# Will this change to a Trainium2 kernel pass its check?

The kernel runs 3 model parts in a row (sana, mpt1b, qwenmoe) on the 8 cores of one Trainium2 chip. It is written with Tile and Bass and kept as a source tree under src/, which a build step joins into one file. The check builds it, runs it in the instruction-level simulator with the race detector on, and compares the outputs with a reference. The source before the change passes.

## The change

~~~diff
--- a/src/common/consts.py
+++ b/src/common/consts.py
@@ -34,7 +34,7 @@
         pairs.append((rows[at + full:at + full + 1, 0:rest], vec[full * P:][None, :]))
         spots.append((name, at, full + 1))
         at += full + 1
-    kit.stream.load(rows, [], pairs)
+    kit.stream.load(rows, pairs, queue=kit.nc.scalar)
     cols = kit.mem.place("block_cols", [P, at], F32)
     for name, first, n in spots:
         kit.live[name] = cols[:, first:first + n]
--- a/src/mpt1b/loads.py
+++ b/src/mpt1b/loads.py
@@ -10,15 +10,15 @@
     live, ins = kit.live, kit.ins
     live["wqkv_m"] = w = kit.mem.place("wqkv_m", [P, 3, cfg.STEPS, cfg.OWN], BF16)
     kit.stream.load(w, [(w[:, j].rearrange("p (c j) n -> p c (j n)", j=2), pairs_of(ins[f"mpt1b_w_{x}"])) for j, x in enumerate("qkv")])
-def projection(kit):
+def projection(kit, after):
     kit.live["wo_m"] = wo = kit.mem.place("wo_m", [P, cfg.STEPS, cfg.OWN], BF16)
-    kit.stream.load(wo, [(wo[:], steps_of(kit.ins["mpt1b_w_o"]))])
-def mlp_up(kit, after):
+    kit.stream.load(wo, [(wo[:], steps_of(kit.ins["mpt1b_w_o"]))], after=after)
+def mlp_up(kit):
     kit.live["wup_m"] = {}
     src = pairs_of(kit.ins["mpt1b_w_up"])
     for c in range(0, 8, 2):
         up = kit.mem.place("wup_m", [P, 4, cfg.HIDDEN], BF16)
-        kit.stream.load(up, [(up[:].rearrange("p (c j) n -> p c (j n)", j=2), src[:, c:c + 2, :])], after=after, short=True)
+        kit.stream.load(up, [(up[:].rearrange("p (c j) n -> p c (j n)", j=2), src[:, c:c + 2, :])], short=True)
         kit.live["wup_m"] |= {2 * c + s: up[:, s, :] for s in range(4)}
 def mlp_down(kit):
     kit.live["wdn_m"] = {}
--- a/src/mpt1b/order.py
+++ b/src/mpt1b/order.py
@@ -35,18 +35,20 @@
         mlp.normalize(kit, 1)
         mlp.statistics(kit, 2)
         mlp.normalize(kit, 2)
-def products(kit, shared, load, send, later):
+def products(kit, shared, send, later, fill):
     live, mem = kit.live, kit.mem
     live |= {"hid_m": {}, "hidT_m": {}}
     live["recv_m"] = {i: mem.place("recv_m", [P, 8, cfg.OWN], BF16) for i in range(cfg.TILES)}
     live["y1"] = kit.nc.dram_tensor("y1_all", [cfg.TILES * P, cfg.WIDTH], BF16)
     with kit.exchange.block("out", [*(x[:] for x in live["recv_m"].values()), live["y1"][:, :], *shared], 11):
-        load(kit, mlp.up(kit, 0, 0))
+        mlp.up(kit, 0, 0)
         mlp.up(kit, 0, 1)
         mlp.turn(kit, 0, 0)
         mlp.up(kit, 1, 0)
         mlp.turn(kit, 0, 1)
+        fill(kit, range(0, 4))
         mlp.down(kit, 0)
+        fill(kit, range(4, 8))
         mlp.up(kit, 1, 1)
         mlp.turn(kit, 1, 0)
         send(kit, 0)
--- a/src/qwenmoe/loads.py
+++ b/src/qwenmoe/loads.py
@@ -3,13 +3,13 @@
 from src.qwenmoe import config as cfg
 def columns(ins):
     return [("g_a_q", ins["qwenmoe_g_a"], cfg.STEPS)]
-def projections(kit, after):
+def projections(kit):
     live, mem, ins = kit.live, kit.mem, kit.ins
     live["wqkv_q"] = w = mem.place("wqkv_q", [P, 3, cfg.STEPS, cfg.OWN], BF16)
     live["brow_q"] = b = mem.place("brow_q", [1, 3 * cfg.OWN], BF16)
     live["turn_q"] = t = mem.place("turn_q", [cfg.SEQS, 2, 64], BF16)
     n = cfg.OWN
-    kit.stream.load(w, [(w[:, j], ins[f"qwenmoe_w_{x}"].rearrange("(p t) n -> p t n", p=P)) for j, x in enumerate("qkv")], after=after)
+    kit.stream.load(w, [(w[:, j], ins[f"qwenmoe_w_{x}"].rearrange("(p t) n -> p t n", p=P)) for j, x in enumerate("qkv")])
     kit.stream.load(b, [], [(b[:, j * n:(j + 1) * n], ins[f"qwenmoe_b_{x}"][None, :]) for j, x in enumerate("qkv")])
     kit.stream.load(t, [], [(t[:, j, :], ins[f"qwenmoe_{x}"][:, :].to_broadcast([cfg.SEQS, 64])) for j, x in enumerate(("cos", "sin"))])
     live["diag_q"] = d = mem.place("diag_q", [P, cfg.PAIRS, cfg.PAIRS], BF16)
--- a/src/qwenmoe/plan.py
+++ b/src/qwenmoe/plan.py
@@ -1,6 +1,6 @@
 SPANS = {
     "wqkv_q": ("outer", 0, 24576, 1), "diag_q": ("outer", 24576, 2048, 1), "brow_q": ("outer", 26624, 1536, 1), "turn_q": ("outer", 28160, 256, 1),
-    "v_q": ("proj", 0, 8192, 2), "kT_q": ("acts", 36864, 16448, 1), "k_q": ("early", 0, 8192, 2), "wo_q": ("up", 0, 8192, 1),
+    "v_q": ("proj", 0, 8192, 2), "kT_q": ("acts", 36864, 16448, 1), "k_q": ("proj", 0, 8192, 2), "wo_q": ("up", 0, 8192, 1),
     "parts_q": ("proj", 28672, 4096, 1), "x_q": ("acts", 8192, 4096, 1), "pick": ("const", 1504, 32, 1),
     "h_q": ("turn", 0, 4096, 1), "y2_q": ("turn", 4096, 4096, 1), "hT_q": ("turn", 8192, 512, 1), "vrow_q": ("turn", 8704, 512, 1),
     "turned_q": ("turn", 9216, 1024, 1), "turn_a": ("turn", 10240, 1024, 1), "turn_b": ("turn", 11264, 1024, 1),
--- a/src/sana/loads.py
+++ b/src/sana/loads.py
@@ -20,6 +20,8 @@
         kit.live[name] = cols[:, k, :]
     kit.stream.load(raw, [], pairs)
     return lambda: kit.nc.vector.tensor_copy(out=cols[:], in_=raw[:])
+def begin(kit):
+    kit.live |= {"x": {}, "wkv": {}, "wq": {}}
 def row_load(kit, i, queue=None):
     kit.live["x"][i] = x = kit.mem.place("x_s", [P, cfg.WIDTH], BF16)
     kit.stream.load(x, [(x[:], kit.ins["sana_x"][i * P:(i + 1) * P, :])], queue=queue)
@@ -33,10 +35,6 @@
     if last:
         out += [(dst[0:64, b - a, :], w[b * P:cfg.WIDTH, cols]), (dst[64:65, b - a, :], bias[None, cols])]
     return out
-def first_rows(kit):
-    kit.live |= {"x": {}, "wkv": {}, "wq": {}}
-    row_load(kit, 0, kit.nc.scalar)
-    row_load(kit, 1, kit.nc.scalar)
 def keys_values(kit):
     live, mem = kit.live, kit.mem
     for c, chunk in enumerate(CHUNKS):
--- a/src/sana/order.py
+++ b/src/sana/order.py
@@ -2,9 +2,11 @@
 from src.common.kit import ACT, BF16, F32, P
 from src.sana import config as cfg, heads, ln_in, loads, mlp
 def first_half(kit, next_load):
-    loads.first_rows(kit)
+    loads.begin(kit)
+    loads.row_load(kit, 0, kit.nc.scalar)
     consts.identity(kit)
     turn_columns = consts.block_columns(kit, loads.first_columns(kit.ins))
+    loads.row_load(kit, 1, kit.nc.scalar)
     loads.keys_values(kit)
     consts.build(kit)
     evac.load_table(kit, ACT.Gelu_apprx_tanh)
@@ -12,21 +14,22 @@
     heads.begin(kit)
     ln_in.stats(kit, 0, range(5))
     ln_in.finish(kit, 0)
-    turn_columns()
     for i in range(cfg.TILES):
         more = i + 1 < cfg.TILES
         if more:
             ln_in.stats(kit, i + 1, range(0, 2))
         ln_in.apply(kit, i)
+        if i == 0:
+            turn_columns()
         ln_in.turn(kit, i)
         if more:
             ln_in.stats(kit, i + 1, range(2, 5))
             ln_in.finish(kit, i + 1)
-        if i == 0:
+        if i == 1:
             loads.queries(kit)
+        if i == 2:
             loads.residuals(kit)
             loads.mix_share(kit)
-        if i == 1:
             own_columns = loads.own_columns(kit, ("g_m", "b_m"))
             loads.row_share(kit, "wup", "sana_w_mup", "sana_b_mup")
             loads.row_share(kit, "wdn", "sana_w_mdown", "sana_b_mdown")
@@ -43,7 +46,7 @@
     live["stat"] = {i: mem.place("stat_all", [P, 8, 6], F32) for i in cfg.ORDER}
     mlp.add_ones(kit, live["h2_all"])
     return [live["mix_all"][:], live["h2_all"][:], *(x[:] for x in live["stat"].values())]
-def mixes(kit, fill):
+def mixes(kit):
     a, b, c, d = cfg.ORDER
     heads.keys_values_out(kit, cfg.TILES - 1)
     with kit.exchange.block("mix", buffers(kit), 12):
@@ -57,12 +60,11 @@
             (heads.mix, b), (heads.turn_queries, c), (heads.queries, d), (heads.send_mix, b),
             (heads.mix, c), (heads.turn_queries, d), (heads.send_mix, c), (heads.mix, d), (heads.send_mix, d),
             (mlp.project, a), (mlp.project, b), (mlp.statistics, a), (mlp.project, c), (mlp.normalize, a), (mlp.statistics, b),
-            (fill[0], range(0, 2)),
-            (mlp.project, d), (mlp.normalize, b), (mlp.up, a), (mlp.statistics, c), (mlp.normalize, c), (fill[0], range(2, 4)),
+            (mlp.project, d), (mlp.normalize, b), (mlp.up, a), (mlp.statistics, c), (mlp.normalize, c),
             (mlp.up, b), (mlp.statistics, d), (mlp.normalize, d),
         ):
             stage(kit, i)
-def products(kit, next_shared, next_rows, fill):
+def products(kit, next_shared, next_rows):
     live, mem = kit.live, kit.mem
     live["hid_all"] = hid = mem.place("hidall_s", [P, cfg.TILES, cfg.STEPS, P], BF16)
     a, b, c, d = cfg.ORDER
@@ -73,7 +75,7 @@
             (mlp.down_start, a), (mlp.up_out, d), (mlp.down, a),
             (mlp.down_start, b), (mlp.down, b), (next_rows[0], a),
             (mlp.down_start, c), (mlp.down, c), (next_rows[1], a), (next_rows[0], b),
-            (mlp.down_start, d), (mlp.down, d), (next_rows[1], b), (next_rows[0], c), (fill[0], range(4, 8)), (next_rows[1], c),
+            (mlp.down_start, d), (mlp.down, d), (next_rows[1], b), (next_rows[0], c), (next_rows[1], c),
         ):
             stage(kit, i)
 
--- a/src/schedule.py
+++ b/src/schedule.py
@@ -9,29 +9,25 @@
     with kit.tc.manual_schedule(engines=ENGINES):
         stages(kit)
 def stages(kit):
-    sana.first_half(kit, early_weights)
+    sana.first_half(kit, mpt_loads.attention)
     columns = consts.columns(kit, mpt_loads.columns(kit.ins) + qwen_loads.columns(kit.ins)), mpt_loads.slopes(kit)
+    sana.mixes(kit)
     for finish in columns:
         finish()
-    keys = (qwen_loads.turn_keys,)
-    qwen_loads.cached(kit, "k")
-    sana.mixes(kit, keys)
-    sana.products(kit, mpt_attention.begin(kit), (mpt_attention.statistics, mpt_attention.normalize), keys)
-    mpt_loads.mlp_up(kit, kit.live["turned"])
+    sana.products(kit, mpt_attention.begin(kit), (mpt_attention.statistics, mpt_attention.normalize))
+    mpt_loads.projection(kit, kit.live["turned"])
+    mpt_loads.mlp_up(kit)
     mpt_loads.mlp_down(kit)
     mpt.attention(kit)
     shared = qwen.begin(kit)
     kit.live["y0"] = y0 = kit.nc.dram_tensor("y0_all", [sana_config.ROWS, sana_config.WIDTH], BF16)
-    mpt.products(kit, [*shared, y0[:, :]], qwen_weights, send_y0, [qwen.ln_in, qwen.qkv, first_output, qwen.attend, qwen.project])
-def early_weights(kit):
-    mpt_loads.attention(kit)
-    mpt_loads.projection(kit)
-def qwen_weights(kit, after):
-    qwen_loads.projections(kit, after)
-    qwen_loads.cached(kit, "v")
+    qwen_loads.cached(kit, "k")
+    qwen_loads.projections(kit)
+    mpt.products(kit, [*shared, y0[:, :]], send_y0, [qwen.ln_in, qwen.qkv, first_output, qwen.attend, qwen.project], qwen_loads.turn_keys)
 def send_y0(kit, i):
     sana_mlp.send_y0(kit, i)
 def first_output(kit):
+    qwen_loads.cached(kit, "v")
     qwen_loads.output(kit)
     for i in range(sana_config.TILES):
         sana_mlp.store(kit, i)
~~~

## Review

The diff moves the block_columns row load in src/common/consts.py from the second list of kit.stream.load to the first, on the scalar queue. Which file defines the stream's load, and which calls pass it queue, after or short?

~~~text
$ grep -rnE 'def load\(|stream\.load\(|class .*Stream|stream =|def place|def cached|def turn_keys' src
src/mpt1b/loads.py:12:    kit.stream.load(w, [(w[:, j].rearrange("p (c j) n -> p c (j n)", j=2), pairs_of(ins[f"mpt1b_w_{x}"])) for j, x in enumerate("qkv")])
src/mpt1b/loads.py:15:    kit.stream.load(wo, [(wo[:], steps_of(kit.ins["mpt1b_w_o"]))])
src/mpt1b/loads.py:21:        kit.stream.load(up, [(up[:].rearrange("p (c j) n -> p c (j n)", j=2), src[:, c:c + 2, :])], after=after, short=True)
src/mpt1b/loads.py:28:        kit.stream.load(down, [(down[:], src[:, s:s + 2, :])], short=True)
src/mpt1b/loads.py:32:    kit.stream.load(raw, [], [(raw[:], kit.ins["mpt1b_slope"][None, :].to_broadcast([P, cfg.HEADS]))])
src/qwenmoe/loads.py:12:    kit.stream.load(w, [(w[:, j], ins[f"qwenmoe_w_{x}"].rearrange("(p t) n -> p t n", p=P)) for j, x in enumerate("qkv")], after=after)
src/qwenmoe/loads.py:13:    kit.stream.load(b, [], [(b[:, j * n:(j + 1) * n], ins[f"qwenmoe_b_{x}"][None, :]) for j, x in enumerate("qkv")])
src/qwenmoe/loads.py:14:    kit.stream.load(t, [], [(t[:, j, :], ins[f"qwenmoe_{x}"][:, :].to_broadcast([cfg.SEQS, 64])) for j, x in enumerate(("cos", "sin"))])
src/qwenmoe/loads.py:17:def cached(kit, name):
src/qwenmoe/loads.py:22:        kit.stream.load(tile, [(tile[:].rearrange("p b t e -> p b (t e)"), src[:, h].rearrange("b (p t) e -> p b (t e)", t=2))])
src/qwenmoe/loads.py:24:def turn_keys(kit, groups):
src/qwenmoe/loads.py:35:    kit.stream.load(wo, [(wo[:], kit.ins["qwenmoe_w_o"].rearrange("(h p) n -> p h n", p=P))])
src/sana/loads.py:21:    kit.stream.load(raw, [], pairs)
src/sana/loads.py:25:    kit.stream.load(x, [(x[:], kit.ins["sana_x"][i * P:(i + 1) * P, :])], queue=queue)
src/sana/loads.py:45:        kit.stream.load(both, k + v)
src/sana/loads.py:52:        kit.stream.load(wq, head_loads(kit, wq[:], "q", chunk))
src/sana/loads.py:61:    kit.stream.load(xres, sp, pool)
src/sana/loads.py:63:    kit.stream.load(bo, sp, pool)
src/sana/loads.py:77:    kit.stream.load(wo, *parts)
src/sana/loads.py:85:    kit.stream.load(dst, *parts)
src/common/kit.py:14:        self.stream = Stream(tc)
src/common/arena.py:45:    def place(self, name, shape, dtype):
src/common/stream.py:4:class Stream:
src/common/stream.py:9:    def load(self, tile, pairs, pool=(), queue=None, after=None, short=False):
src/common/consts.py:25:    kit.stream.load(raw, [], pairs)
src/common/consts.py:37:    kit.stream.load(rows, [], pairs)
src/build.py:158:def load(name):
src/build.py:181:    def place(name):
~~~

The stream's load is src/common/stream.py:9; of the printed calls, src/sana/loads.py:25 passes a queue, src/mpt1b/loads.py:21 and src/qwenmoe/loads.py:12 pass after, and src/mpt1b/loads.py:21 and 28 pass short. What semaphores, counts and waits does load attach to the two lists, and what does after guard?

~~~text
$ cat -n src/common/stream.py | sed -n '1,60p'
1	from concourse import mybir
2	RING, POOL_RING = 14, 6
3	SHORT = 1024
4	class Stream:
5	    def __init__(self, tc):
6	        self.tc, self.nc, self.turn, self.pool_turn = tc, tc.nc, 0, 0
7	        self.ring = [tc.alloc_semaphore(f"stream{i}") for i in range(RING)]
8	        self.pool_ring = [tc.alloc_semaphore(f"pool_stream{i}") for i in range(POOL_RING)]
9	    def load(self, tile, pairs, pool=(), queue=None, after=None, short=False):
10	        if short:
11	            pairs = [(dst[:, s], src[:, s]) for dst, src in pairs for s in range(dst.shape[1])]
12	        done = {}
13	        if pairs:
14	            sem = self.ring[self.turn % RING]
15	            self.turn += 1
16	            done[sem, 16 * len(pairs)] = [tile]
17	        if pool:
18	            pool_sem = self.pool_ring[self.pool_turn % POOL_RING]
19	            self.pool_turn += 1
20	            done[pool_sem, 16 * len(pool)] = [tile]
21	        with self.tc.tile_critical(name="load", done=done):
22	            if after is not None:
23	                info = mybir.DependencyInfo(mybir.DependencyClass.Sync, mybir.DependencyReason.DATA)
24	                self.tc.add_manual_dep(self.tc.active_crit_inst, after.ins.name, info, reason="load policy")
25	            for dst, src in pairs:
26	                more = {"max_dma_last_dim": SHORT} if short else {}
27	                (queue or self.nc.sync).dma_start(out=dst, in_=src, **more).then_inc(sem, 16)
28	            for dst, src in pool:
29	                with self.nc.allow_non_contiguous_dma("vectors of a few hundred values"):
30	                    self.nc.gpsimd.dma_start(out=dst, in_=src).then_inc(pool_sem, 16)
~~~

Each load with a non-empty first list takes the next of 14 ring semaphores by turn (stream.py:14-15), counts 16 per pair, and after adds one manual dependence on the critical block; only the pool list runs under allow_non_contiguous_dma (line 29). In the hunk of consts.py, what do rows and its pairs look like, and which earlier writer of rows precedes the load?

~~~text
$ cat -n src/common/consts.py | sed -n '1,75p'
1	from concourse.masks import make_identity
2	from src.common import transpose
3	from src.common.kit import ALU, BF16, F32, P
4	def identity(kit):
5	    kit.live["ident"] = ident = kit.mem.place("ident", [P, P], BF16)
6	    make_identity(kit.nc, ident[:])
7	    kit.live["power"] = power = kit.mem.place("power", [P, 1], F32)
8	    kit.nc.gpsimd.memset(power[:], -0.5)
9	def build(kit):
10	    nc, live = kit.nc, kit.live
11	    live["ones"] = ones = kit.mem.place("ones", [P, P], BF16)
12	    nc.gpsimd.memset(ones[:], 1.0)
13	    live["mask"] = mask = kit.mem.place("mask", [P, P], BF16)
14	    nc.gpsimd.memset(mask[:], 0.0)
15	    for b in range(4):
16	        nc.gpsimd.memset(mask[32 * b:32 * b + 32, 32 * b:32 * b + 32], 1.0)
17	def columns(kit, vectors):
18	    width = sum(n for _, _, n in vectors)
19	    raw, cols = kit.mem.place("cols_raw", [P, width], BF16), kit.mem.place("cols", [P, width], F32)
20	    pairs, at = [], 0
21	    for name, vec, n in vectors:
22	        pairs.append((raw[:, at:at + n], vec.rearrange("(p n) -> p n", n=n)))
23	        kit.live[name] = cols[:, at:at + n]
24	        at += n
25	    kit.stream.load(raw, [], pairs)
26	    return lambda: kit.nc.vector.tensor_copy(out=cols[:], in_=raw[:])
27	def block_columns(kit, vectors):
28	    rows = kit.mem.place("rows", [P, P], BF16)
29	    kit.nc.gpsimd.memset(rows[:], 0.0)
30	    pairs, spots, at = [], [], 0
31	    for name, vec in vectors:
32	        full, rest = vec.shape[0] // P, vec.shape[0] % P
33	        pairs.append((rows[at:at + full, :], vec[0:full * P].rearrange("(r c) -> r c", c=P)))
34	        pairs.append((rows[at + full:at + full + 1, 0:rest], vec[full * P:][None, :]))
35	        spots.append((name, at, full + 1))
36	        at += full + 1
37	    kit.stream.load(rows, [], pairs)
38	    cols = kit.mem.place("block_cols", [P, at], F32)
39	    for name, first, n in spots:
40	        kit.live[name] = cols[:, first:first + n]
41	    def turn():
42	        bank = transpose.blocks(kit, [rows[:]])
43	        kit.nc.vector.tensor_copy(out=cols[:], in_=bank[:, 0, 0:at])
44	    return turn
~~~

Those lines showed one earlier writer, the gpsimd memset of rows (consts.py:29), and contiguous row slices of a vector (33-34); the sole reader in the file is turn (42). The diff also moves k_q onto region proj and delays the columns copies. Which tiles does each plan place at which offsets and sizes?

~~~text
$ grep -rnE '": \("|SPANS|REGIONS' src
src/mpt1b/plan.py:1:SPANS = {
src/mpt1b/plan.py:2:    "wqkv_m": ("proj", 0, 24576, 1), "wo_m": ("proj", 24576, 8192, 1), "wdn_m": ("early", 0, 8192, 4), "wup_m": ("up", 0, 8192, 4),
src/mpt1b/plan.py:3:    "slope": ("const", 1440, 8, 1), "slope_raw": ("const", 1472, 4, 1),
src/mpt1b/plan.py:4:    "kT_m": ("outer", 10112, 1536, 1), "v_m": ("outer", 11648, 1536, 1), "qk_m": ("outer", 13184, 1024, 2),
src/mpt1b/plan.py:5:    "qT_m": ("outer", 15232, 512, 2), "mixed_m": ("outer", 16256, 512, 2),
src/mpt1b/plan.py:6:    "s_m": ("outer", 20224, 1536, 2), "soft_e": ("outer", 23296, 768, 2), "soft_p": ("outer", 24832, 768, 2), "pT_m": ("outer", 26368, 768, 2),
src/mpt1b/plan.py:7:    "gap": ("outer", 27904, 1536, 1),
src/mpt1b/plan.py:8:    "hT_m": ("early", 18432, 12288, 1), "mixall_m": ("acts", 0, 12288, 1), "h2all_m": ("acts", 12288, 12288, 1), "alibi": ("acts", 55296, 3072, 1),
src/mpt1b/plan.py:9:    "hid_m": ("acts", 24576, 2048, 2), "hidT_m": ("acts", 28672, 2048, 3), "part_m": ("acts", 0, 4096, 2), "recv_m": ("proj", 16384, 4096, 3),
src/main.py:19:        schedule.run(Kit(ctx, tc, ins, outs, sana_plan.SPANS, mpt_plan.SPANS, qwen_plan.SPANS))
src/qwenmoe/plan.py:1:SPANS = {
src/qwenmoe/plan.py:2:    "wqkv_q": ("outer", 0, 24576, 1), "diag_q": ("outer", 24576, 2048, 1), "brow_q": ("outer", 26624, 1536, 1), "turn_q": ("outer", 28160, 256, 1),
src/qwenmoe/plan.py:3:    "v_q": ("proj", 0, 8192, 2), "kT_q": ("acts", 36864, 16448, 1), "k_q": ("early", 0, 8192, 2), "wo_q": ("up", 0, 8192, 1),
src/qwenmoe/plan.py:4:    "parts_q": ("proj", 28672, 4096, 1), "x_q": ("acts", 8192, 4096, 1), "pick": ("const", 1504, 32, 1),
src/qwenmoe/plan.py:5:    "h_q": ("turn", 0, 4096, 1), "y2_q": ("turn", 4096, 4096, 1), "hT_q": ("turn", 8192, 512, 1), "vrow_q": ("turn", 8704, 512, 1),
src/qwenmoe/plan.py:6:    "turned_q": ("turn", 9216, 1024, 1), "turn_a": ("turn", 10240, 1024, 1), "turn_b": ("turn", 11264, 1024, 1),
src/qwenmoe/plan.py:7:    "vT_q": ("turn", 12288, 128, 1), "pT_q": ("turn", 12416, 128, 1), "own_q": ("turn", 12544, 64, 1), "new_q": ("turn", 12608, 128, 1),
src/qwenmoe/plan.py:8:    "mixT_q": ("const", 1600, 64, 1), "qe_q": ("turn", 8192, 514, 1), "qp_q": ("turn", 8736, 514, 1), "part_q": ("turn", 0, 4096, 1),
src/sana/plan.py:1:SPANS = {
src/sana/plan.py:2:    "wo_s": ("outer", 0, 10080, 1), "wup_s": ("outer", 10112, 10080, 1), "wdn_s": ("outer", 20224, 10080, 1),
src/sana/plan.py:3:    "wkv_s": ("early", 0, 6912, 3), "wq_s": ("early", 20736, 3456, 3), "h2all_s": ("up", 0, 18432, 1),
src/sana/plan.py:4:    "x_s": ("acts", 0, 4480, 4), "mixall_s": ("acts", 0, 18432, 1),
src/sana/plan.py:5:    "hT_s": ("acts", 18432, 18432, 1), "hidall_s": ("acts", 18432, 18432, 1),
src/sana/plan.py:6:    "k_s": ("acts", 36864, 2304, 1), "v_s": ("acts", 39168, 2304, 1), "xres_s": ("acts", 41472, 2240, 1), "bo_s": ("acts", 43712, 576, 1),
src/sana/plan.py:7:    "state_s": ("acts", 44288, 832, 1), "q_s": ("acts", 45120, 576, 3), "qT_s": ("acts", 46848, 768, 3), "mixed_s": ("acts", 49152, 576, 3),
src/sana/plan.py:8:    "own_raw": ("small", 1952, 32, 1), "own_cols": ("const", 1536, 32, 1), "hid": ("turn", 4032, 576, 3), "den_s": ("turn", 5760, 64, 3), "xb_s": ("turn", 8192, 4480, 1),
src/common/arena.py:16:    "ident": ("const", 0, 256, 1), "mask": ("const", 256, 256, 1), "ones": ("const", 512, 256, 1), "rows": ("const", 768, 256, 1),
src/common/arena.py:17:    "block_cols": ("const", 1024, 160, 1), "cols": ("const", 1184, 160, 1), "cols_raw": ("small", 1600, 96, 1), "spare": ("const", 1408, 4, 1), "power": ("const", 1376, 4, 1),
src/common/arena.py:18:    "stats": ("small", 1696, 128, 2), "mv": ("small", 256, 32, 4), "rstd": ("small", 384, 32, 4), "spread": ("small", 512, 32, 4),
src/common/arena.py:19:    "stat_own": ("small", 640, 32, 4), "stat_all": ("rows", 6784, 192, 7),
src/common/arena.py:20:    "soft_top": ("small", 1344, 32, 2), "soft_sum": ("small", 1408, 32, 2), "soft_inv": ("small", 1472, 32, 2), "soft_kept": ("small", 1536, 32, 2),
src/common/arena.py:21:    "x1": ("rows", 0, 1120, 4), "y0": ("rows", 4480, 576, 4),
src/common/arena.py:22:    "turned": ("turn", 0, 768, 3), "normal": ("turn", 2304, 576, 3),
~~~

The plans showed k_q at early 0 to 16384; the diff moves it onto proj 0 to 16384, where wqkv_m (proj 0 to 24576) and v_q (proj 0 to 16384) also lie. Following the hunks of src/sana/order.py: what stands around turn_columns, the moved loads and next_rows?

~~~text
$ cat -n src/sana/order.py | sed -n '1,80p'
1	from src.common import consts, evac
2	from src.common.kit import ACT, BF16, F32, P
3	from src.sana import config as cfg, heads, ln_in, loads, mlp
4	def first_half(kit, next_load):
5	    loads.first_rows(kit)
6	    consts.identity(kit)
7	    turn_columns = consts.block_columns(kit, loads.first_columns(kit.ins))
8	    loads.keys_values(kit)
9	    consts.build(kit)
10	    evac.load_table(kit, ACT.Gelu_apprx_tanh)
11	    ln_in.begin(kit)
12	    heads.begin(kit)
13	    ln_in.stats(kit, 0, range(5))
14	    ln_in.finish(kit, 0)
15	    turn_columns()
16	    for i in range(cfg.TILES):
17	        more = i + 1 < cfg.TILES
18	        if more:
19	            ln_in.stats(kit, i + 1, range(0, 2))
20	        ln_in.apply(kit, i)
21	        ln_in.turn(kit, i)
22	        if more:
23	            ln_in.stats(kit, i + 1, range(2, 5))
24	            ln_in.finish(kit, i + 1)
25	        if i == 0:
26	            loads.queries(kit)
27	            loads.residuals(kit)
28	            loads.mix_share(kit)
29	        if i == 1:
30	            own_columns = loads.own_columns(kit, ("g_m", "b_m"))
31	            loads.row_share(kit, "wup", "sana_w_mup", "sana_b_mup")
32	            loads.row_share(kit, "wdn", "sana_w_mdown", "sana_b_mdown")
33	            next_load(kit)
34	        if i > 0:
35	            heads.keys_values_out(kit, i - 1)
36	        heads.keys_values(kit, i)
37	    own_columns()
38	def buffers(kit):
39	    live, mem = kit.live, kit.mem
40	    live |= {"x1": {}, "hid": {}, "ln2": {}, "y0_own": {}}
41	    live["mix_all"] = mem.place("mixall_s", [P, cfg.TILES, cfg.STEPS, P], BF16)
42	    live["h2_all"] = mem.place("h2all_s", [P, cfg.TILES, cfg.STEPS, P], BF16)
43	    live["stat"] = {i: mem.place("stat_all", [P, 8, 6], F32) for i in cfg.ORDER}
44	    mlp.add_ones(kit, live["h2_all"])
45	    return [live["mix_all"][:], live["h2_all"][:], *(x[:] for x in live["stat"].values())]
46	def mixes(kit, fill):
47	    a, b, c, d = cfg.ORDER
48	    heads.keys_values_out(kit, cfg.TILES - 1)
49	    with kit.exchange.block("mix", buffers(kit), 12):
50	        heads.queries(kit, a)
51	        heads.states(kit)
52	        heads.turn_queries(kit, a)
53	        heads.queries(kit, b)
54	        mlp.residual(kit)
55	        for stage, i in (
56	            (heads.mix, a), (heads.turn_queries, b), (heads.queries, c), (heads.send_mix, a),
57	            (heads.mix, b), (heads.turn_queries, c), (heads.queries, d), (heads.send_mix, b),
58	            (heads.mix, c), (heads.turn_queries, d), (heads.send_mix, c), (heads.mix, d), (heads.send_mix, d),
59	            (mlp.project, a), (mlp.project, b), (mlp.statistics, a), (mlp.project, c), (mlp.normalize, a), (mlp.statistics, b),
60	            (fill[0], range(0, 2)),
61	            (mlp.project, d), (mlp.normalize, b), (mlp.up, a), (mlp.statistics, c), (mlp.normalize, c), (fill[0], range(2, 4)),
62	            (mlp.up, b), (mlp.statistics, d), (mlp.normalize, d),
63	        ):
64	            stage(kit, i)
65	def products(kit, next_shared, next_rows, fill):
66	    live, mem = kit.live, kit.mem
67	    live["hid_all"] = hid = mem.place("hidall_s", [P, cfg.TILES, cfg.STEPS, P], BF16)
68	    a, b, c, d = cfg.ORDER
69	    with kit.exchange.block("hid", [hid[:], *next_shared], 10):
70	        mlp.add_ones(kit, hid)
71	        for stage, i in (
72	            (mlp.up_out, a), (mlp.up, c), (mlp.up_out, b), (mlp.up, d), (mlp.up_out, c),
73	            (mlp.down_start, a), (mlp.up_out, d), (mlp.down, a),
74	            (mlp.down_start, b), (mlp.down, b), (next_rows[0], a),
75	            (mlp.down_start, c), (mlp.down, c), (next_rows[1], a), (next_rows[0], b),
76	            (mlp.down_start, d), (mlp.down, d), (next_rows[1], b), (next_rows[0], c), (fill[0], range(4, 8)), (next_rows[1], c),
77	        ):
78	            stage(kit, i)
~~~

With k_q moved by the diff, spans overlap: k_q with wqkv_m and v_q on proj, so that v_q and k_q are no longer apart. Following mem.place to src/common/arena.py: where does a placement put a tile's bytes?

~~~text
$ cat -n src/common/arena.py | sed -n '1,75p'
1	from concourse import mybir
2	BYTES = {mybir.dt.float32: 4, mybir.dt.bfloat16: 2, mybir.dt.int32: 4}
3	TOTAL = 212858
4	SIZES = (
5	    ("const", 2048),
6	    ("small", 2048),
7	    ("outer", 30336),
8	    ("proj", 32896),
9	    ("up", 32768),
10	    ("early", 32768),
11	    ("acts", 58368),
12	    ("rows", 8128),
13	    ("turn", 12736),
14	)
15	COMMON = {
16	    "ident": ("const", 0, 256, 1), "mask": ("const", 256, 256, 1), "ones": ("const", 512, 256, 1), "rows": ("const", 768, 256, 1),
17	    "block_cols": ("const", 1024, 160, 1), "cols": ("const", 1184, 160, 1), "cols_raw": ("small", 1600, 96, 1), "spare": ("const", 1408, 4, 1), "power": ("const", 1376, 4, 1),
18	    "stats": ("small", 1696, 128, 2), "mv": ("small", 256, 32, 4), "rstd": ("small", 384, 32, 4), "spread": ("small", 512, 32, 4),
19	    "stat_own": ("small", 640, 32, 4), "stat_all": ("rows", 6784, 192, 7),
20	    "soft_top": ("small", 1344, 32, 2), "soft_sum": ("small", 1408, 32, 2), "soft_inv": ("small", 1472, 32, 2), "soft_kept": ("small", 1536, 32, 2),
21	    "x1": ("rows", 0, 1120, 4), "y0": ("rows", 4480, 576, 4),
22	    "turned": ("turn", 0, 768, 3), "normal": ("turn", 2304, 576, 3),
23	}
24	BANK = 2048
25	BANKS = {
26	    "k": (0, 2), "v": (2, 2), "q": (0, 2), "nd": (2, 2),
27	    "mm": (0, 4), "tr": (4, 4),
28	    "ab": (0, 2), "c": (2, 1), "pv": (3, 1), "s": (4, 2), "tr2": (6, 2),
29	    "one": (4, 2), "keys": (6, 2),
30	}
31	class Arena:
32	    def __init__(self, ctx, tc, *plans):
33	        first, at = {}, 0
34	        for name, size in SIZES:
35	            first[name], at = at, at + size
36	        assert at <= TOTAL, at
37	        limit = dict(SIZES)
38	        self.spans = {}
39	        for plan in (COMMON, *plans):
40	            for name, (region, offset, size, slots) in plan.items():
41	                assert name not in self.spans and offset + (-(-size // 32) * 32) * slots <= limit[region], name
42	                self.spans[name] = (first[region] + offset, size, slots)
43	        self.pool = ctx.enter_context(tc.sbuf_pool(name="arena", bufs=1))
44	        self.psum = ctx.enter_context(tc.psum_pool(name="banks", bufs=1))
45	    def place(self, name, shape, dtype):
46	        at, size, slots = self.spans[name]
47	        need = BYTES[dtype]
48	        for n in shape[1:]:
49	            need *= n
50	        assert need <= size, (name, need, size)
51	        return self.pool.tile(list(shape), dtype, name=name, tag=name, offset=at, bufs=slots)
52	    def bank(self, kind, shape, dtype=mybir.dt.float32):
53	        first, slots = BANKS[kind]
54	        whole = self.psum.tile([128, BANK // BYTES[dtype]], dtype, name=kind, tag=kind, offset=first * BANK, bufs=slots)
55	        return shaped(whole, shape)
56	def shaped(whole, shape):
57	    n = 1
58	    for x in shape[1:]:
59	        n *= x
60	    part = whole[:shape[0], 0:n]
61	    return part if len(shape) == 2 else part.rearrange("p (a b) -> p a b", b=shape[2])
~~~

Arena tiles are Tile tiles at fixed offsets (arena.py:45-51); order.py showed fill between next_rows[0] and next_rows[1] of tile c. Hazards: A, k_q over wqkv_m or v_q on proj; B, keys banks (6,2) beside mpt banks; C, after=live["turned"] naming a later or stale instruction; D, ring semaphores shared by sync and scalar; E, late columns copy. Where are turned and the banks set?

~~~text
$ grep -rnE '"turned"|\.bank\("|live\["keys"\]|k_q|v_q"|kT_q|"cols"|transpose\.blocks' src
src/mpt1b/mlp.py:6:    bank = mem.bank("one", [P, cfg.OWN])
src/mpt1b/mlp.py:22:    bank = kit.mem.bank("mm", [P, 512])
src/mpt1b/mlp.py:30:    out = transpose.blocks(kit, [hid[:, b * P:(b + 1) * P] for b in range(4 * half, 4 * half + 4)], "tr2")
src/mpt1b/mlp.py:36:        bank = mem.bank("mm", [P, 512])
src/mpt1b/mlp.py:43:    bank = mem.bank("one", [P, cfg.OWN])
src/mpt1b/attention.py:33:        live["ab_m"][i] = mem.bank("ab", [P, 2 * N]), mem.bank("c", [P, N])
src/mpt1b/attention.py:45:    bank = transpose.blocks(kit, [live["qk_m"][i][:, b * P:(b + 1) * P] for b in range(4)], "tr2")
src/mpt1b/attention.py:53:        bank = mem.bank("s", [P, n])
src/mpt1b/attention.py:61:    out = mem.bank("pv", [P, cfg.HEADS, P])
src/mpt1b/attention.py:64:        turned = transpose.blocks(kit, [p[:, b * P:(b + 1) * P] for b in range(i + 1)], "tr2")
src/qwenmoe/plan.py:2:    "wqkv_q": ("outer", 0, 24576, 1), "diag_q": ("outer", 24576, 2048, 1), "brow_q": ("outer", 26624, 1536, 1), "turn_q": ("outer", 28160, 256, 1),
src/qwenmoe/plan.py:3:    "v_q": ("proj", 0, 8192, 2), "kT_q": ("acts", 36864, 16448, 1), "k_q": ("early", 0, 8192, 2), "wo_q": ("up", 0, 8192, 1),
src/qwenmoe/attention.py:13:        bank = transpose.blocks(kit, [h[:, s::cfg.STEPS] for s in range(first, first + 8)], "tr2")
src/qwenmoe/attention.py:19:    hT, w, bias, one = live["hT_q"], live["wqkv_q"], live["brow_q"], live["ones"][0:1, 0:b]
src/qwenmoe/attention.py:20:    qk, v = mem.bank("mm", [P, 2 * n])[:b], mem.bank("mm", [P, n])[:b]
src/qwenmoe/attention.py:30:    bank = transpose.blocks(kit, blocks, "tr2")
src/qwenmoe/attention.py:33:    evac.copy(kit, pairs(live["kT_q"][:, :, cfg.PAST]), bank[:, 2:4, 0:b], "act")
src/qwenmoe/attention.py:51:    s = mem.bank("mm", [P, cfg.PAST + 1])[:n]
src/qwenmoe/attention.py:52:    matmul.add_up(nc, s, [(live["diag_q"][:, j, :], live["kT_q"][:, j, :]) for j in range(n)])
src/qwenmoe/attention.py:54:    bank = transpose.blocks(kit, [p[:, t * P:(t + 1) * P] for t in (0, 1)], "tr2")
src/qwenmoe/attention.py:59:    spread = mem.bank("mm", [P, n])
src/qwenmoe/attention.py:61:    mix = mem.bank("mm", [P, n])
src/qwenmoe/attention.py:63:        matmul.add_up(nc, mix[:, j:j + 1], [(live["v_q"][j][:, t, :], pT[:, t, j:j + 1]) for t in (0, 1)])
src/qwenmoe/attention.py:73:        bank = mem.bank("mm", [P, 512])
src/qwenmoe/attention.py:81:        bank = mem.bank("mm", [P, 512])
src/qwenmoe/loads.py:8:    live["wqkv_q"] = w = mem.place("wqkv_q", [P, 3, cfg.STEPS, cfg.OWN], BF16)
src/qwenmoe/loads.py:26:        kit.live["kT_q"] = kit.mem.place("kT_q", [P, cfg.PAIRS, cfg.PAST + 1], BF16)
src/qwenmoe/loads.py:27:    keys, kT = kit.live["k_q"], kit.live["kT_q"]
src/qwenmoe/loads.py:29:        bank = transpose.blocks(kit, [keys[j][:, t, :] for j in range(4 * g, 4 * g + 4) for t in (0, 1)], "keys")
src/sana/mlp.py:11:    bank = mem.bank("mm", [P, cfg.OWN])
src/sana/mlp.py:22:        kit.live[key] = kit.mem.bank("mm", [P, cfg.OWN])
src/sana/ln_in.py:20:        bank = transpose.blocks(kit, [h[:, s * P:min((s + 1) * P, cfg.WIDTH)] for s in steps])
src/sana/heads.py:19:    bk, bv = mem.bank("k", [P, cfg.WIN]), mem.bank("v", [P, cfg.WIN])
src/sana/heads.py:33:        bank = mem.bank("tr", [P, P + 1])
src/sana/heads.py:41:    bank = mem.bank("q", [P, cfg.WIN])
src/sana/heads.py:48:    bank = transpose.blocks(kit, [live["q"][i][:, at:at + n] for at, n in BLOCKS])
src/sana/heads.py:54:    bank = mem.bank("nd", [P, 3, WIDE])
src/schedule.py:20:    mpt_loads.mlp_up(kit, kit.live["turned"])
src/common/arena.py:17:    "block_cols": ("const", 1024, 160, 1), "cols": ("const", 1184, 160, 1), "cols_raw": ("small", 1600, 96, 1), "spare": ("const", 1408, 4, 1), "power": ("const", 1376, 4, 1),
src/common/arena.py:22:    "turned": ("turn", 0, 768, 3), "normal": ("turn", 2304, 576, 3),
(45 lines in all)
~~~

The keys banks (6,2) overlap tr2 (6,2), tr (4,4); mpt's one and qwen's mm lie lower; the grep gave only 40 of 45 lines and no setter of turned, so hazard C stays open. Following src/qwenmoe/loads.py:26-29: how does cached place k_q and v_q, and which readers release k_q?

~~~text
$ cat -n src/qwenmoe/loads.py | sed -n '1,50p'
1	from src.common import evac, transpose
2	from src.common.kit import BF16, P
3	from src.qwenmoe import config as cfg
4	def columns(ins):
5	    return [("g_a_q", ins["qwenmoe_g_a"], cfg.STEPS)]
6	def projections(kit, after):
7	    live, mem, ins = kit.live, kit.mem, kit.ins
8	    live["wqkv_q"] = w = mem.place("wqkv_q", [P, 3, cfg.STEPS, cfg.OWN], BF16)
9	    live["brow_q"] = b = mem.place("brow_q", [1, 3 * cfg.OWN], BF16)
10	    live["turn_q"] = t = mem.place("turn_q", [cfg.SEQS, 2, 64], BF16)
11	    n = cfg.OWN
12	    kit.stream.load(w, [(w[:, j], ins[f"qwenmoe_w_{x}"].rearrange("(p t) n -> p t n", p=P)) for j, x in enumerate("qkv")], after=after)
13	    kit.stream.load(b, [], [(b[:, j * n:(j + 1) * n], ins[f"qwenmoe_b_{x}"][None, :]) for j, x in enumerate("qkv")])
14	    kit.stream.load(t, [], [(t[:, j, :], ins[f"qwenmoe_{x}"][:, :].to_broadcast([cfg.SEQS, 64])) for j, x in enumerate(("cos", "sin"))])
15	    live["diag_q"] = d = mem.place("diag_q", [P, cfg.PAIRS, cfg.PAIRS], BF16)
16	    kit.nc.gpsimd.memset(d[:], 0.0)
17	def cached(kit, name):
18	    live, src = kit.live, kit.ins[f"qwenmoe_{name}_past"]
19	    live[f"{name}_q"] = {}
20	    for h in range(cfg.HEADS):
21	        tile = kit.mem.place(f"{name}_q", [P, cfg.SEQS, 2, P], BF16)
22	        kit.stream.load(tile, [(tile[:].rearrange("p b t e -> p b (t e)"), src[:, h].rearrange("b (p t) e -> p b (t e)", t=2))])
23	        live[f"{name}_q"] |= {h * cfg.SEQS + b: tile[:, b] for b in range(cfg.SEQS)}
24	def turn_keys(kit, groups):
25	    if groups[0] == 0:
26	        kit.live["kT_q"] = kit.mem.place("kT_q", [P, cfg.PAIRS, cfg.PAST + 1], BF16)
27	    keys, kT = kit.live["k_q"], kit.live["kT_q"]
28	    for g in groups:
29	        bank = transpose.blocks(kit, [keys[j][:, t, :] for j in range(4 * g, 4 * g + 4) for t in (0, 1)], "keys")
30	        evac.copy(kit, kT[:, 4 * g:4 * g + 4, 0:cfg.PAST].rearrange("p j (t s) -> p j t s", t=2),
31	                  bank[:].rearrange("p (j t) s -> p j t s", t=2), "act" if g % 2 else "dve")
32	def output(kit):
33	    live, mem = kit.live, kit.mem
34	    live["wo_q"] = wo = mem.place("wo_q", [P, cfg.HEADS, cfg.WIDTH], BF16)
35	    kit.stream.load(wo, [(wo[:], kit.ins["qwenmoe_w_o"].rearrange("(h p) n -> p h n", p=P))])
~~~

Hazard C needs the setter of turned, and hazard B needs the banks held by mpt. Following mpt_attention.begin, statistics and normalize from src/schedule.py to src/mpt1b/attention.py: which buffers are shared there, and which use cols?

~~~text
$ cat -n src/mpt1b/attention.py | sed -n '1,80p'
1	from src.common import evac, matmul, norm, rows, softmax, transpose
2	from src.common.kit import ALU, BF16, F32, P
3	from src.mpt1b import config as cfg
4	N = cfg.OWN
5	def biases(kit):
6	    nc, mem, live = kit.nc, kit.mem, kit.live
7	    n = cfg.TILES * P
8	    gap = mem.place("gap", [P, n], F32)
9	    nc.gpsimd.iota(gap[:], pattern=[[-1, n]], base=n - P, channel_multiplier=1, allow_small_or_imprecise_dtypes=True)
10	    live["alibi"] = alibi = mem.place("alibi", [P, cfg.HEADS, n], F32)
11	    for h in range(cfg.HEADS):
12	        nc.vector.tensor_scalar(alibi[:, h, :], gap[:], live["slope"][:, h:h + 1], None, op0=ALU.mult)
13	        nc.gpsimd.affine_select(out=alibi[:, h, :], in_=alibi[:, h, :], pattern=[[-1, n]], compare_op=ALU.is_ge,
14	                                fill=cfg.MASKED, base=n - P, channel_multiplier=1)
15	def begin(kit):
16	    live, mem = kit.live, kit.mem
17	    live["hT_m"] = hT = mem.place("hT_m", [P, cfg.TILES, cfg.STEPS, P], BF16)
18	    live["stat_y0"] = {i + cfg.FIRST: mem.place("stat_all", [P, 8, 6], F32) for i in range(cfg.TILES)}
19	    live["kT_m"] = mem.place("kT_m", [P, cfg.HEADS, cfg.TILES * P], BF16)
20	    live["v_m"] = mem.place("v_m", [P, cfg.TILES, N], BF16)
21	    live |= {"qk_m": {}, "qT_m": {}, "p_m": {}, "ab_m": {}, "ln1_m": {}}
22	    return [hT[:], *(x[:] for x in live["stat_y0"].values())]
23	def statistics(kit, row_tile):
24	    kit.live["ln1_m"][row_tile] = norm.finish(kit, kit.live["stat_y0"][row_tile][:], cfg.EPS)
25	def normalize(kit, row_tile):
26	    live = kit.live
27	    h = rows.normalized(kit, live["y0_own"][row_tile][:, 0:N], live["ln1_m"][row_tile])
28	    rows.turn_and_send(kit, h[:], live["hT_m"][:, row_tile - cfg.FIRST], "tr2", live["g_a_m"], pairs=True)
29	def qkv(kit, i, part=range(cfg.STEPS)):
30	    live, mem, nc = kit.live, kit.mem, kit.nc
31	    hT, w = live["hT_m"], live["wqkv_m"]
32	    if part[0] == 0:
33	        live["ab_m"][i] = mem.bank("ab", [P, 2 * N]), mem.bank("c", [P, N])
34	    ab, c = live["ab_m"][i]
35	    for s in part:
36	        edge = dict(start=s == 0, stop=s == cfg.STEPS - 1)
37	        nc.tensor.matmul(ab[:], lhsT=hT[:, i, s, :], rhs=w[:, 0:2, s, :], **edge)
38	        nc.tensor.matmul(c[:], lhsT=hT[:, i, s, :], rhs=w[:, 2, s, :], **edge)
39	    if part[-1] == cfg.STEPS - 1:
40	        live["qk_m"][i] = qk = mem.place("qk_m", [P, 2 * N], BF16)
41	        evac.copy(kit, qk[:], ab[:], "dve")
42	        evac.copy(kit, live["v_m"][:, i, :], c[:], "act")
43	def turn_qk(kit, i):
44	    live = kit.live
45	    bank = transpose.blocks(kit, [live["qk_m"][i][:, b * P:(b + 1) * P] for b in range(4)], "tr2")
46	    live["qT_m"][i] = qT = kit.mem.place("qT_m", [P, cfg.HEADS, P], BF16)
47	    evac.copy(kit, qT[:], bank[:, 0:2, :], "act")
48	    evac.copy(kit, live["kT_m"][:, :, i * P:(i + 1) * P], bank[:, 2:4, :], "dve")
49	def scores(kit, i):
50	    live, mem, nc = kit.live, kit.mem, kit.nc
51	    n, full = (i + 1) * P, cfg.TILES * P
52	    for h in range(cfg.HEADS):
53	        bank = mem.bank("s", [P, n])
54	        nc.tensor.matmul(bank[:], lhsT=live["qT_m"][i][:, h, :], rhs=live["kT_m"][:, h, 0:n], start=True, stop=True)
55	        s = mem.place("s_m", [P, full], F32)
56	        nc.vector.scalar_tensor_tensor(s[:, :n], bank[:], cfg.SCALE, live["alibi"][:, h, full - n:], op0=ALU.mult, op1=ALU.add)
57	        live["p_m"][i, h] = softmax.rows(kit, s[:, :n], P)
58	def values(kit, i):
59	    live, mem = kit.live, kit.mem
60	    mixed = mem.place("mixed_m", [P, cfg.HEADS, P], BF16)
61	    out = mem.bank("pv", [P, cfg.HEADS, P])
62	    for h in range(cfg.HEADS):
63	        p = live["p_m"][i, h]
64	        turned = transpose.blocks(kit, [p[:, b * P:(b + 1) * P] for b in range(i + 1)], "tr2")
65	        pT = mem.place("pT_m", [P, cfg.TILES, P], BF16)
66	        evac.copy(kit, pT[:, :i + 1, :], turned[:], "act" if h else "dve")
67	        matmul.add_up(kit.nc, out[:, h, :], [(live["v_m"][:, b, h * P:(h + 1) * P], pT[:, b, :]) for b in range(i + 1)])
68	    evac.copy(kit, mixed[:], out[:], "act")
69	    every = live["mix_m"][:, i].rearrange("p (c h) r -> p c h r", h=cfg.HEADS)
70	    kit.exchange.send((every, mixed[:], "R p h r -> S p R h r", None))
~~~

A: wqkv_m's reader is the tensor engine in qkv (attention.py:37-38), k_q's is transpose.blocks (loads.py:29). E: normalize reads g_a_m (line 28) after the new place of finish. D now weighs most: block_columns takes a ring turn on scalar. Following sana/order.py to src/sana/loads.py: how many ring and pool turns precede wqkv_m, and on which queues?

~~~text
$ cat -n src/sana/loads.py | sed -n '8,87p'
8	    return [("g_a", ins["sana_g_a"]), ("b_a", ins["sana_b_a"])]
9	def own(ap, core, axis):
10	    main, tail = ds(core * cfg.MAIN, cfg.MAIN), ds(core * cfg.TAIL + MOST, cfg.TAIL)
11	    cut = (lambda at: ap[at]) if axis == 0 else (lambda at: ap[:, at])
12	    return [(slice(0, cfg.MAIN), cut(main)), (slice(cfg.MAIN, cfg.OWN), cut(tail))]
13	def own_columns(kit, names):
14	    raw, cols = kit.mem.place("own_raw", [P, len(names), 3], BF16), kit.mem.place("own_cols", [P, len(names), 3], F32)
15	    kit.nc.gpsimd.memset(raw[:], 0.0)
16	    pairs = []
17	    for k, name in enumerate(names):
18	        (_, main), (_, tail) = own(kit.ins[f"sana_{name}"], kit.pool_id, 0)
19	        pairs += [(raw[:, k, 0:2], main.rearrange("(j p) -> p j", j=2)), (raw[0:cfg.TAIL, k, 2:3], tail[:, None])]
20	        kit.live[name] = cols[:, k, :]
21	    kit.stream.load(raw, [], pairs)
22	    return lambda: kit.nc.vector.tensor_copy(out=cols[:], in_=raw[:])
23	def row_load(kit, i, queue=None):
24	    kit.live["x"][i] = x = kit.mem.place("x_s", [P, cfg.WIDTH], BF16)
25	    kit.stream.load(x, [(x[:], kit.ins["sana_x"][i * P:(i + 1) * P, :])], queue=queue)
26	def head_loads(kit, dst, name, chunk):
27	    w, bias = kit.ins[f"sana_w_{name}"], kit.ins[f"sana_b_{name}"]
28	    cols = ds(smin(kit.sp_id * cfg.WIN, cfg.LAST), cfg.WIN)
29	    a, b = chunk
30	    last = b == cfg.STEPS
31	    b -= last
32	    out = [(dst[:, 0:b - a, :], w[a * P:b * P, cols].rearrange("(t p) c -> p t c", p=P))]
33	    if last:
34	        out += [(dst[0:64, b - a, :], w[b * P:cfg.WIDTH, cols]), (dst[64:65, b - a, :], bias[None, cols])]
35	    return out
36	def first_rows(kit):
37	    kit.live |= {"x": {}, "wkv": {}, "wq": {}}
38	    row_load(kit, 0, kit.nc.scalar)
39	    row_load(kit, 1, kit.nc.scalar)
40	def keys_values(kit):
41	    live, mem = kit.live, kit.mem
42	    for c, chunk in enumerate(CHUNKS):
43	        both = mem.place("wkv_s", [P, 6, 2 * cfg.WIN], BF16)
44	        k, v = (head_loads(kit, both[:, :, n * cfg.WIN:(n + 1) * cfg.WIN], x, chunk) for n, x in enumerate("kv"))
45	        kit.stream.load(both, k + v)
46	        live["wkv"] |= {s: both[:, s - chunk[0], :] for s in range(*chunk)}
47	        if c:
48	            row_load(kit, c + 1)
49	def queries(kit):
50	    for chunk in CHUNKS:
51	        wq = kit.mem.place("wq_s", [P, 6, cfg.WIN], BF16)
52	        kit.stream.load(wq, head_loads(kit, wq[:], "q", chunk))
53	        kit.live["wq"] |= {s: wq[:, s - chunk[0], :] for s in range(*chunk)}
54	def both(kit, ap, axis):
55	    return own(ap, kit.sp_id, axis)[0], own(ap, kit.pool_id, axis)[1]
56	def residuals(kit):
57	    live, mem, ins = kit.live, kit.mem, kit.ins
58	    live["xres"] = xres = mem.place("xres_s", [P, cfg.TILES, cfg.OWN], BF16)
59	    live["bo"] = bo = mem.place("bo_s", [P, cfg.OWN], BF16)
60	    sp, pool = ([(xres[:, :, at], x.rearrange("(t p) c -> p t c", p=P))] for at, x in both(kit, ins["sana_x"], 1))
61	    kit.stream.load(xres, sp, pool)
62	    sp, pool = ([(bo[:, at], x[None, :].to_broadcast([P, x.shape[0]]))] for at, x in both(kit, ins["sana_b_o"], 0))
63	    kit.stream.load(bo, sp, pool)
64	def mix_share(kit):
65	    kit.live["wo"] = wo = kit.mem.place("wo_s", [P, cfg.STEPS, cfg.OWN], BF16)
66	    parts = []
67	    for at, cols in both(kit, kit.ins["sana_w_o"], 1):
68	        rows = cols[0:7 * cfg.WIN, :].rearrange("(c q) n -> q c n", c=7)
69	        pairs = [(wo[:, j:14:2, at], rows[j * P:(j + 1) * P]) for j in (0, 1)]
70	        pairs.append((wo[64:P, 14, at], cols[cfg.LAST + 64:cfg.LAST + P, :]))
71	        pairs.append((wo[:, 15, at], cols[cfg.LAST + P:cfg.LAST + 2 * P, :]))
72	        parts.append(pairs)
73	    for at, cols in own(kit.ins["sana_w_o"], kit.pool_id, 1):
74	        for c in range(8):
75	            first = min(cfg.WIN * c, cfg.LAST) + 2 * P
76	            parts[1].append((wo[16 * c:16 * c + 16, 16:18, at], cols[first:first + 32, :].rearrange("(p h) n -> p h n", h=2)))
77	    kit.stream.load(wo, *parts)
78	def row_share(kit, name, weight, bias):
79	    kit.live[name] = dst = kit.mem.place(f"{name}_s", [P, cfg.STEPS, cfg.OWN], BF16)
80	    parts = []
81	    for at, cols in both(kit, kit.ins[weight], 1):
82	        parts.append([(dst[:, 0:16, at], cols[0:MOST, :].rearrange("(s p) n -> p s n", p=P)),
83	                      (dst[0:96, 16:18, at], cols[MOST:, :].rearrange("(q h) n -> q h n", h=2))])
84	    parts[1] += [(dst[96:97, 16, at], x[None, :]) for at, x in own(kit.ins[bias], kit.pool_id, 0)]
85	    kit.stream.load(dst, *parts)
~~~

Counted from printed loads, wup, wdn and wqkv_m take turns 14, 15, 16 after the change, so wdn shares ring 1 with block_columns and wqkv_m shares ring 2 with row 1; before, wdn and wqkv_m shared with rows 0 and 1 (CHUNKS likely three). For C and E: where is turned set, and which lines read the columns?

~~~text
$ grep -rnE 'turned\b|"g_a|"g_m|"b_a"|"b_m|"g_b|^CHUNKS|CHUNKS =' src
src/mpt1b/config.py:10:STAT_CHUNKS = 4
src/mpt1b/mlp.py:16:    rows.turn_and_send(kit, h[:], live["h2_m"][:, i], "tr2", live["g_m_m"], pairs=True)
src/mpt1b/attention.py:28:    rows.turn_and_send(kit, h[:], live["hT_m"][:, row_tile - cfg.FIRST], "tr2", live["g_a_m"], pairs=True)
src/mpt1b/attention.py:64:        turned = transpose.blocks(kit, [p[:, b * P:(b + 1) * P] for b in range(i + 1)], "tr2")
src/mpt1b/attention.py:66:        evac.copy(kit, pT[:, :i + 1, :], turned[:], "act" if h else "dve")
src/mpt1b/loads.py:4:    return [("g_a_m", ins["mpt1b_g_a"], 2), ("g_m_m", ins["mpt1b_g_m"], 2)]
src/qwenmoe/config.py:8:STAT_CHUNKS = 4
src/qwenmoe/attention.py:14:        gain = live["g_a_q"][:, first:first + 8].unsqueeze(2).to_broadcast([P, 8, cfg.SEQS])
src/qwenmoe/attention.py:26:    turned = turn(kit, qk.rearrange("p (g e) -> p g e", e=P))
src/qwenmoe/attention.py:29:    blocks = [turned[:, g, :] for g in range(4)] + [v_row[:, h * P:(h + 1) * P] for h in (0, 1)]
src/qwenmoe/loads.py:5:    return [("g_a_q", ins["qwenmoe_g_a"], cfg.STEPS)]
src/sana/config.py:11:STAT_CHUNKS = 5
src/sana/mlp.py:33:    rows.turn_and_send(kit, h[:], live["h2_all"][:, i], scale=live["g_m"], bias=live["b_m"])
src/sana/order.py:30:            own_columns = loads.own_columns(kit, ("g_m", "b_m"))
src/sana/ln_in.py:23:            evac.affine(kit, live["hT"][:n, s, i * P:(i + 1) * P], bank[:n, b, :], live["g_a"][:n, s:s + 1], live["b_a"][:n, s:s + 1], "act")
src/sana/loads.py:6:CHUNKS = ((0, 6), (6, 12), (12, 18))
src/sana/loads.py:8:    return [("g_a", ins["sana_g_a"]), ("b_a", ins["sana_b_a"])]
src/schedule.py:20:    mpt_loads.mlp_up(kit, kit.live["turned"])
src/common/arena.py:22:    "turned": ("turn", 0, 768, 3), "normal": ("turn", 2304, 576, 3),
src/common/rows.py:15:    mine = kit.mem.place("turned", [P, 3, P], BF16)
src/common/rows.py:23:            kit.live["turned"] = evac.affine(kit, mine[:n, b, :], bank[:n, b, :], scale[:n, b:b + 1], bias and bias[:n, b:b + 1], engine)
~~~

CHUNKS is three, so the counted turns stand; turned is set by evac.affine (rows.py:23) in normalize; g_a_m, g_m_m and g_a_q are read in mpt1b and qwenmoe lines (attention.py:28, mlp.py:16, attention.py:14) and not in printed sana lines. For D: what does the library do when a done semaphore serves a second critical block?

~~~text
$ grep -rnE 'in done\b|done\.items|done: |done=|crit.*(reuse|sem_val|clear)|(reuse|share).*semaphore|semaphore.*(reus|earlier|previous)' lib/concourse
(library or docs, not printed)
~~~

The output of the library grep is not printed, so no line here shows how reuse is ordered. D therefore stays open; A, C and E rest on printed lines, with Tile's release of overlapping tiles not opened. Does the changed kernel pass, or does the ring reuse fail?

## Verdict

1. The change moves block_columns from the pool list to the scalar queue, delays the columns copies, moves k_q to proj, and runs turn_keys inside mpt.products.
2. Memory: k_q now covers proj 0 to 16384, with wqkv_m (read in mpt1b/attention.py:37-38, emitted before the k_q load) and v_q (emitted in first_output, listed in later). recv_m starts at 16384. These are Tile tiles at fixed offsets (arena.py:45-51); Tile likely waits for their readers. That library code was not read.
3. PSUM: keys and tr2 both use banks (6,2); one is (4,2) and mm is (0,4). The order in mpt1b/order.py was seen only in the diff; a block is likely avoided.
4. Columns: finish precedes sana.products, where attention.py:28 reads g_a_m. The sana mixes read g_m and b_m from own_columns (sana/mlp.py:33), so the delay leaves no early read.
5. Load policy: rows.py:23 sets turned in normalize, emitted before projection; wo_m goes first on sync and the wup loads follow it there.
6. Weighing most: the ring has 14 semaphores. Turns 14, 15, 16 are wup, wdn, wqkv_m, sharing with row 0, block_columns and row 1. Before, wdn and wqkv_m shared with rows 0 and 1, also across sync and scalar. The ordering of reuse was not read and is open; Tile likely supplies it.
7. The dropped after on wqkv_q is also open. The likely outcome is a pass.

Forecast: passes.

## The check

~~~text
tile_stack_sana_mpt1b_qwenmoe.py: 30 modules, 1079 lines
Relative error of output 0 in the simulator: 2.831e-03
Relative error of output 1 in the simulator: 4.243e-03
Relative error of output 2 in the simulator: 5.217e-03
1 passed
~~~

## What the pass rests on

The check printed one pass. The choice to test is the region of k_q: in early it would lie over wdn_m (early 0 to 32768), loaded before mpt.attention. In the hunk of src/mpt1b/order.py, does turn_keys, now fill, stand ahead of the mlp.down stages, and how many down stages follow it?

~~~text
$ cat -n src/mpt1b/order.py | sed -n '1,75p'
1	from src.common import evac
2	from src.common.kit import ACT, BF16, F32, P
3	from src.mpt1b import attention as att, config as cfg, mlp
4	HALF = range(0, 8), range(8, 16)
5	def attention(kit):
6	    live, mem = kit.live, kit.mem
7	    live["mix_m"] = mix = mem.place("mixall_m", [P, cfg.TILES, cfg.STEPS, P], BF16)
8	    live["h2_m"] = h2 = mem.place("h2all_m", [P, cfg.TILES, cfg.STEPS, P], BF16)
9	    live["stat_m"] = {i: mem.place("stat_all", [P, 8, 6], F32) for i in range(cfg.TILES)}
10	    live |= {"x1_m": {}, "ln2_m": {}}
11	    with kit.exchange.block("mpt", [mix[:], h2[:], *(x[:] for x in live["stat_m"].values())], 9):
12	        evac.load_table(kit, ACT.Exp)
13	        att.biases(kit)
14	        att.qkv(kit, 0)
15	        att.turn_qk(kit, 0)
16	        att.qkv(kit, 1, HALF[0])
17	        att.scores(kit, 0)
18	        att.qkv(kit, 1, HALF[1])
19	        att.turn_qk(kit, 1)
20	        att.values(kit, 0)
21	        att.qkv(kit, 2, HALF[0])
22	        att.scores(kit, 1)
23	        att.qkv(kit, 2, HALF[1])
24	        att.turn_qk(kit, 2)
25	        att.values(kit, 1)
26	        att.scores(kit, 2)
27	        mlp.project(kit, 0)
28	        att.values(kit, 2)
29	        mlp.project(kit, 1)
30	        evac.load_table(kit, ACT.Gelu_apprx_tanh)
31	        mlp.statistics(kit, 0)
32	        mlp.project(kit, 2)
33	        mlp.normalize(kit, 0)
34	        mlp.statistics(kit, 1)
35	        mlp.normalize(kit, 1)
36	        mlp.statistics(kit, 2)
37	        mlp.normalize(kit, 2)
38	def products(kit, shared, send, later, fill):
39	    live, mem = kit.live, kit.mem
40	    live |= {"hid_m": {}, "hidT_m": {}}
41	    live["recv_m"] = {i: mem.place("recv_m", [P, 8, cfg.OWN], BF16) for i in range(cfg.TILES)}
42	    live["y1"] = kit.nc.dram_tensor("y1_all", [cfg.TILES * P, cfg.WIDTH], BF16)
43	    with kit.exchange.block("out", [*(x[:] for x in live["recv_m"].values()), live["y1"][:, :], *shared], 11):
44	        mlp.up(kit, 0, 0)
45	        mlp.up(kit, 0, 1)
46	        mlp.turn(kit, 0, 0)
47	        mlp.up(kit, 1, 0)
48	        mlp.turn(kit, 0, 1)
49	        fill(kit, range(0, 4))
50	        mlp.down(kit, 0)
51	        fill(kit, range(4, 8))
52	        mlp.up(kit, 1, 1)
53	        mlp.turn(kit, 1, 0)
54	        send(kit, 0)
55	        mlp.finish(kit, 0)
56	        send(kit, 1)
57	        mlp.up(kit, 2, 0)
58	        mlp.turn(kit, 1, 1)
59	        later[0](kit)
60	        mlp.down(kit, 1)
61	        later[1](kit)
62	        mlp.up(kit, 2, 1)
63	        mlp.turn(kit, 2, 0)
64	        send(kit, 2)
65	        mlp.finish(kit, 1)
66	        send(kit, 3)
67	        later[2](kit)
68	        mlp.turn(kit, 2, 1)
69	        mlp.down(kit, 2)
70	        later[3](kit)
71	        mlp.store(kit, 0)
72	        mlp.store(kit, 1)
73	        mlp.finish(kit, 2)
74	        mlp.store(kit, 2)
75	        later[4](kit)
~~~

For the same choice of region, following mlp.down from the diff to src/mpt1b/mlp.py: which engine and which lines read the wdn_m tiles in down?

~~~text
$ cat -n src/mpt1b/mlp.py | sed -n '1,55p'
1	from src.common import evac, matmul, norm, rows, transpose
2	from src.common.kit import ACT, ALU, BF16, F32, P
3	from src.mpt1b import config as cfg
4	def project(kit, i):
5	    live, mem = kit.live, kit.mem
6	    bank = mem.bank("one", [P, cfg.OWN])
7	    matmul.add_up(kit.nc, bank[:], [(live["mix_m"][:, i, s, :], live["wo_m"][:, s, :]) for s in range(cfg.STEPS)])
8	    live["x1_m"][i] = x1 = mem.place("x1", [P, cfg.OWN], F32)
9	    kit.nc.vector.tensor_tensor(x1[:], bank[:], live["y0_own"][i + cfg.FIRST][:, 0:cfg.OWN], op=ALU.add)
10	    rows.send_stats(kit, x1[:], live["stat_m"][i][:])
11	def statistics(kit, i):
12	    kit.live["ln2_m"][i] = norm.finish(kit, kit.live["stat_m"][i][:], cfg.EPS)
13	def normalize(kit, i):
14	    live = kit.live
15	    h = rows.normalized(kit, live["x1_m"][i][:], live["ln2_m"][i])
16	    rows.turn_and_send(kit, h[:], live["h2_m"][:, i], "tr2", live["g_m_m"], pairs=True)
17	def up(kit, i, half):
18	    live = kit.live
19	    at = slice(half * 512, (half + 1) * 512)
20	    if half == 0:
21	        live["hid_m"][i] = kit.mem.place("hid_m", [P, cfg.HIDDEN], BF16)
22	    bank = kit.mem.bank("mm", [P, 512])
23	    matmul.add_up(kit.nc, bank[:], [(live["h2_m"][:, i, s, :], live["wup_m"][s][:, at]) for s in range(cfg.STEPS)])
24	    return kit.nc.scalar.activation(live["hid_m"][i][:, at], bank[:], ACT.Gelu_apprx_tanh)
25	def turn(kit, i, half):
26	    live = kit.live
27	    hid = live["hid_m"][i]
28	    if half == 0:
29	        live["hidT_m"][i] = kit.mem.place("hidT_m", [P, cfg.HIDDEN // P, P], BF16)
30	    out = transpose.blocks(kit, [hid[:, b * P:(b + 1) * P] for b in range(4 * half, 4 * half + 4)], "tr2")
31	    evac.copy(kit, live["hidT_m"][i][:, half * 4:half * 4 + 4, :], out[:], "dve")
32	def down(kit, i):
33	    live, mem = kit.live, kit.mem
34	    part = mem.place("part_m", [P, cfg.WIDTH], BF16)
35	    for c in range(4):
36	        bank = mem.bank("mm", [P, 512])
37	        at = slice(c * 512, (c + 1) * 512)
38	        matmul.add_up(kit.nc, bank[:], [(live["hidT_m"][i][:, s, :], live["wdn_m"][s][:, at]) for s in range(8)])
39	        evac.copy(kit, part[:, at], bank[:], "act" if c % 2 else "dve")
40	    kit.exchange.send((live["recv_m"][i][:], part[:], "R p (S f) -> S p R f", None), form="rearrange")
41	def finish(kit, i):
42	    live, mem, nc = kit.live, kit.mem, kit.nc
43	    bank = mem.bank("one", [P, cfg.OWN])
44	    matmul.add_up(nc, bank[:], [(live["ident"][:], live["recv_m"][i][:, c, :]) for c in range(8)])
45	    mine = mem.place("y0", [P, cfg.OWN], BF16)
46	    nc.vector.tensor_tensor(mine[:], bank[:], live["x1_m"][i][:], op=ALU.add)
47	    spread = lambda ap: ap.rearrange("p (c n) -> p c n", c=8)
48	    moves = [(spread(live["y1"][i * P:(i + 1) * P]), mine[:], "R p f -> S p R f", None)]
49	    if i == 0:
50	        moves.insert(0, (spread(live["x_q"][:]), mine[0:live["x_q"].shape[0], :], "R p f -> S p R f", None))
51	    kit.exchange.send(*moves)
52	def store(kit, i):
53	    at = slice(i * P, (i + 1) * P)
54	    kit.nc.sync.dma_start(out=kit.outs[1][at, :], in_=kit.live["y1"][at, :])
~~~

For the order of placements, in src/schedule.py as changed: does mlp_down, which places wdn_m, stand before cached for k, and does cached for v stand after the turn_keys calls?

~~~text
$ cat -n src/schedule.py | sed -n '1,40p'
1	from concourse import mybir
2	from src.common import consts
3	from src.common.kit import BF16
4	from src.mpt1b import attention as mpt_attention, loads as mpt_loads, order as mpt
5	from src.qwenmoe import attention as qwen, loads as qwen_loads
6	from src.sana import config as sana_config, mlp as sana_mlp, order as sana
7	ENGINES = {getattr(mybir.EngineType, x) for x in ("PE", "Activation", "DVE", "Pool", "SP")}
8	def run(kit):
9	    with kit.tc.manual_schedule(engines=ENGINES):
10	        stages(kit)
11	def stages(kit):
12	    sana.first_half(kit, mpt_loads.attention)
13	    columns = consts.columns(kit, mpt_loads.columns(kit.ins) + qwen_loads.columns(kit.ins)), mpt_loads.slopes(kit)
14	    sana.mixes(kit)
15	    for finish in columns:
16	        finish()
17	    sana.products(kit, mpt_attention.begin(kit), (mpt_attention.statistics, mpt_attention.normalize))
18	    mpt_loads.projection(kit, kit.live["turned"])
19	    mpt_loads.mlp_up(kit)
20	    mpt_loads.mlp_down(kit)
21	    mpt.attention(kit)
22	    shared = qwen.begin(kit)
23	    kit.live["y0"] = y0 = kit.nc.dram_tensor("y0_all", [sana_config.ROWS, sana_config.WIDTH], BF16)
24	    qwen_loads.cached(kit, "k")
25	    qwen_loads.projections(kit)
26	    mpt.products(kit, [*shared, y0[:, :]], send_y0, [qwen.ln_in, qwen.qkv, first_output, qwen.attend, qwen.project], qwen_loads.turn_keys)
27	def send_y0(kit, i):
28	    sana_mlp.send_y0(kit, i)
29	def first_output(kit):
30	    qwen_loads.cached(kit, "v")
31	    qwen_loads.output(kit)
32	    for i in range(sana_config.TILES):
33	        sana_mlp.store(kit, i)
~~~

In src/qwenmoe/plan.py as changed: on which line does the span of k_q stand?

~~~text
$ cat -n src/qwenmoe/plan.py | sed -n '1,10p'
1	SPANS = {
2	    "wqkv_q": ("outer", 0, 24576, 1), "diag_q": ("outer", 24576, 2048, 1), "brow_q": ("outer", 26624, 1536, 1), "turn_q": ("outer", 28160, 256, 1),
3	    "v_q": ("proj", 0, 8192, 2), "kT_q": ("acts", 36864, 16448, 1), "k_q": ("proj", 0, 8192, 2), "wo_q": ("up", 0, 8192, 1),
4	    "parts_q": ("proj", 28672, 4096, 1), "x_q": ("acts", 8192, 4096, 1), "pick": ("const", 1504, 32, 1),
5	    "h_q": ("turn", 0, 4096, 1), "y2_q": ("turn", 4096, 4096, 1), "hT_q": ("turn", 8192, 512, 1), "vrow_q": ("turn", 8704, 512, 1),
6	    "turned_q": ("turn", 9216, 1024, 1), "turn_a": ("turn", 10240, 1024, 1), "turn_b": ("turn", 11264, 1024, 1),
7	    "vT_q": ("turn", 12288, 128, 1), "pT_q": ("turn", 12416, 128, 1), "own_q": ("turn", 12544, 64, 1), "new_q": ("turn", 12608, 128, 1),
8	    "mixT_q": ("const", 1600, 64, 1), "qe_q": ("turn", 8192, 514, 1), "qp_q": ("turn", 8736, 514, 1), "part_q": ("turn", 0, 4096, 1),
9	}
~~~

Line 3 of the plan holds the k_q span. schedule.py:20 places wdn_m before k_q (line 24); order.py:49 runs turn_keys on groups 0 to 3 ahead of down at lines 50, 60 and 69, and mlp.py:38 reads wdn_m there. With k_q back in early, does the build find the cycle?

The span of k_q in proj keeps it off wdn_m. Early 0 to 16384 is the first two of the four wdn_m slots of 8192 bytes, placed at schedule.py:20 before k_q at line 24. With k_q in early, its load must wait until down has read wdn_m for row tile 2 (order.py:69), while the tensor engine runs turn_keys (order.py:49) on k_q first. Each waits on the other, so the kernel should fail with a deadlock, likely named by Tile's scheduler as a tile slot at the build.

~~~diff
--- a/src/qwenmoe/plan.py
+++ b/src/qwenmoe/plan.py
@@ -1,6 +1,6 @@
 SPANS = {
     "wqkv_q": ("outer", 0, 24576, 1), "diag_q": ("outer", 24576, 2048, 1), "brow_q": ("outer", 26624, 1536, 1), "turn_q": ("outer", 28160, 256, 1),
-    "v_q": ("proj", 0, 8192, 2), "kT_q": ("acts", 36864, 16448, 1), "k_q": ("proj", 0, 8192, 2), "wo_q": ("up", 0, 8192, 1),
+    "v_q": ("proj", 0, 8192, 2), "kT_q": ("acts", 36864, 16448, 1), "k_q": ("early", 0, 8192, 2), "wo_q": ("up", 0, 8192, 1),
     "parts_q": ("proj", 28672, 4096, 1), "x_q": ("acts", 8192, 4096, 1), "pick": ("const", 1504, 32, 1),
     "h_q": ("turn", 0, 4096, 1), "y2_q": ("turn", 4096, 4096, 1), "hT_q": ("turn", 8192, 512, 1), "vrow_q": ("turn", 8704, 512, 1),
     "turned_q": ("turn", 9216, 1024, 1), "turn_a": ("turn", 10240, 1024, 1), "turn_b": ("turn", 11264, 1024, 1),
~~~

Deadlock, likely at the build: the k_q slot in early waits for the release of wdn_m by the down products, which stand behind turn_keys on the tensor engine, and turn_keys waits for the k_q load.

~~~text
tile_stack_sana_mpt1b_qwenmoe.py: 30 modules, 1079 lines
E   concourse.bass_interp.DeadlockException: Deadlock detected!
E   Tile k_q_1836 (needed by I-2719, InstRemoteWaitInc from src/common/stream.py:21) is waiting for a slot of tag 'k_q' (without tag= or offset=, a tile's tag is its name) of pool 'arena' (bufs=2); live tiles on the bytes of that tag's free slots: wdn_m_1392, wdn_m_1398.
E   If tiles on the same bytes must be live at the same time, give one of them other bytes, for example with offset= or a larger ring window.
Core 0 deadlocked waiting for tile slot k_q_1836 (space=SB, bytes=1048576, tag=Some("k_q_arena_95")) in I-2719
(cores stuck: [0]; every core's waits and its program are in check.log)
1 failed
~~~

## Why

src/schedule.py as changed places wdn_m (line 20) before k_q (line 24), and src/mpt1b/order.py runs turn_keys on k_q (line 49) ahead of mlp.down, which reads wdn_m. The span of k_q in proj, in src/qwenmoe/plan.py, keeps it off wdn_m in early. With only that span back in early, Tile's scheduler reported a deadlock at the build: k_q waited for a slot while two wdn_m tiles were live on its bytes. The runs do not isolate the place of turn_keys, the shifted ring semaphores, the later columns copies or the dropped after on wqkv_q.

Here k_q in early held where its load and turn_keys came before the placement of wdn_m, as in the source before the change; with wdn_m placed first and read after the first turn_keys call, k_q failed in early and held in proj.

Read before the verdict: src/common/stream.py:1-60, src/common/consts.py:1-75, src/sana/order.py:1-80, src/common/arena.py:1-75, src/qwenmoe/loads.py:1-50, src/mpt1b/attention.py:1-80, src/sana/loads.py:8-87.
